# Will this change to a Trainium2 kernel pass its check?

The kernel runs 3 model parts in a row (beit, qwen317, starcoder3) on the 8 cores of one Trainium2 chip. It is written with Tile and Bass and kept as a source tree under src/, which a build step joins into one file. The check builds it, runs it in the instruction-level simulator with the race detector on, and compares the outputs with a reference. The source before the change passes.

## The change

~~~diff
--- a/src/beit/plan.py
+++ b/src/beit/plan.py
@@ -13,7 +13,7 @@
 ]
 FFN = [("fc", (128, 2, KT, 128), BF), ("hid", (128, 2, HID), BF), ("hidT", (128, 2, KH, 128), BF)]
 SEMS = ("c.x0", "c.x1", "c.x2", "c.x3", "c.x4", "c.xo", "c.pb", "l.dv", "l.pl", "l.act", "l.pe", "l.ev", "l.fold", "q.pe", "a.sc", "a.mx", "a.av", "a.dv", "a.t1", "a.me", "a.op", "o.pl")
-FAR = tuple(f"x.s{n}" for n in range(4)) + tuple(f"x.g{n}" for n in range(4)) + ("x.y0",)
+FAR = tuple(f"x.s{n}" for n in range(4)) + tuple(f"x.g{n}" for n in range(4)) + ("x.y0", "x.p0", "x.p1", "x.p2")
 def place(k):
     arena.place(k, WEIGHTS, arena.WA, arena.WB)
     for name, at, limit in (("fr", arena.AGX, arena.RSX), ("bs", arena.RSX, arena.PART)):
--- a/src/schedule.py
+++ b/src/schedule.py
@@ -1,6 +1,6 @@
 from src import setup
 from src.beit import down, ln_in, mid, mix, oproj, out, plan as beit, qkv, scores, up
-from src.common import arena, consts, order, stream, vectors
+from src.common import arena, consts, exchange, order, stream, vectors
 from src.common.core import ACTF
 from src.qwen317 import down as q_down, gate_up, ln_in as q_in, mid as q_mid, mix as q_mix, oproj as q_oproj, out as q_out
 from src.qwen317 import plan as qwen, qkv as q_qkv, scores as q_scores, tables
@@ -33,7 +33,11 @@
     first = stream.issue(k, first, qwen.loads_ffn(k, {0: [("a.op", 5), ("x.q1", 16)], 16: [("mm", 17), ("x.qf1", 16)]}), 4)
     stream.issue(k, first, star.loads(k, {0: [("mm", 23)], 26: [("mm", 26)]}), 5)
     consts.emit(k)
+    k.pool.wait_ge(k.s["c.dve"], 1)
+    probe(k, 0)
     beit_qkv(k)
+    k.pool.wait_ge(k.s["q.pe"], 5)
+    probe(k, 2)
     tables.emit(k)
     mid.prepare(k)
     beit_attention(k)
@@ -45,6 +49,10 @@
     for name, count in [("ys", 15), ("hs0", SENDS[0]), ("hs1", SENDS[1])] + [(f"ls{n}", 24 // 5 + (n < 24 % 5)) for n in range(5)]:
         k.pool.wait_ge(k.s[name], 16 * count)
 SENDS = (5, 5)
+def probe(k, n):
+    exchange.gather(k, k["fr2"][:, :, n * 16 : n * 16 + 16], k["warm"][:, 0:16], f"x.p{n}", "pp")
+    k.pool.wait_ge(k.s[f"x.p{n}"], 16)
+    k.pool.wait_ge(k.s["pp"], 16 * (n + 1))
 def beit_qkv(k):
     k.pe.wait_ge(k.s["c.dve"], 1)
     consts.busy(k, 12, k.ps[2][:, 512:1024])
@@ -65,6 +73,7 @@
     ln_in.normalize(k, 3)
     ln_in.stats(k, 4)
     ln_in.normalize(k, 4)
+    probe(k, 1)
     ln_in.turn(k, 2)
     ln_in.copy_out(k, 2)
     qkv.matmul(k, 1)
--- a/src/setup.py
+++ b/src/setup.py
@@ -17,7 +17,7 @@
         k.dram[name] = k.nc.dram_tensor(name + "_rows", [tokens, width], BF)
 def semaphores(k):
     order.alloc_far(k, beit.FAR + qwen.FAR + star.FAR)
-    order.alloc(k, order.SHARED + consts.SEMS + vectors.SEMS + beit.SEMS + qwen.SEMS + ("ys", "d.y0", "d.y1", "d.y2c0", "d.y2c1", "d.end"))
+    order.alloc(k, order.SHARED + consts.SEMS + vectors.SEMS + beit.SEMS + qwen.SEMS + ("ys", "pp", "d.y0", "d.y1", "d.y2c0", "d.y2c1", "d.end"))
     stream.alloc(k)
 def first_loads(k):
     vectors.load_columns(k, k.act)
~~~

## Review

The diff adds three probe gathers into fr2 and waits on the pool engine in src/schedule.py. Starting from that hunk: which calls surround the three probes?

~~~text
$ cat -n src/schedule.py | sed -n '1,80p'
1	from src import setup
2	from src.beit import down, ln_in, mid, mix, oproj, out, plan as beit, qkv, scores, up
3	from src.common import arena, consts, order, stream, vectors
4	from src.common.core import ACTF
5	from src.qwen317 import down as q_down, gate_up, ln_in as q_in, mid as q_mid, mix as q_mix, oproj as q_oproj, out as q_out
6	from src.qwen317 import plan as qwen, qkv as q_qkv, scores as q_scores, tables
7	from src.starcoder3 import down as s_down, ln_in as s_in, out as s_out, plan as star, up as s_up
8	def run(k):
9	    nc = k.nc
10	    with arena.slab(nc):
11	        setup.place(k)
12	        setup.semaphores(k)
13	        done = {}
14	        with k.tc.tile_critical(name="stack", done=done):
15	            body(k)
16	            order.finish(k, k.s["d.end"])
17	            for name in ("y0", "y1"):
18	                done[(k.s["d." + name], 1)] = [k.dram[name][:, :]]
19	            for j in range(2):
20	                done[(k.s[f"d.y2c{j}"], 1)] = [k[f"y2g{j}"][:]]
21	            done[(k.s["d.end"], 5)] = [t[:] for name, t in k.t.items() if not name.startswith("y2g")] + [p[:] for p in k.ps]
22	        for n, name in enumerate(("y0", "y1")):
23	            nc.sync.dma_start(out=k.outs[n][:, :], in_=k.dram[name][:, :], max_dma_last_dim=2048)
24	        for j in range(2):
25	            nc.sync.dma_start(out=k.outs[2][j * 128 : j * 128 + 128, :], in_=k[f"y2g{j}"][:])
26	def collected(k, name, far, pieces):
27	    k.pool.wait_ge(k.s[far], 16 * pieces)
28	    k.pool.sem_inc(k.s["d." + name], 1)
29	def body(k):
30	    first = setup.first_loads(k)
31	    first = stream.issue(k, first, beit.loads(k)[4:] + qwen.loads(k), 6)
32	    setup.later_loads(k)
33	    first = stream.issue(k, first, qwen.loads_ffn(k, {0: [("a.op", 5), ("x.q1", 16)], 16: [("mm", 17), ("x.qf1", 16)]}), 4)
34	    stream.issue(k, first, star.loads(k, {0: [("mm", 23)], 26: [("mm", 26)]}), 5)
35	    consts.emit(k)
36	    beit_qkv(k)
37	    tables.emit(k)
38	    mid.prepare(k)
39	    beit_attention(k)
40	    beit_ffn(k)
41	    qwen_attention(k)
42	    qwen_ffn(k)
43	    star_layer(k)
44	    collected(k, "y2c1", "x.y2c1", 3)
45	    for name, count in [("ys", 15), ("hs0", SENDS[0]), ("hs1", SENDS[1])] + [(f"ls{n}", 24 // 5 + (n < 24 % 5)) for n in range(5)]:
46	        k.pool.wait_ge(k.s[name], 16 * count)
47	SENDS = (5, 5)
48	def beit_qkv(k):
49	    k.pe.wait_ge(k.s["c.dve"], 1)
50	    consts.busy(k, 12, k.ps[2][:, 512:1024])
51	    consts.means(k)
52	    for i in range(3):
53	        ln_in.stats(k, i)
54	        ln_in.normalize(k, i)
55	    vectors.columns(k)
56	    ln_in.turn(k, 0)
57	    ln_in.biases(k)
58	    ln_in.stats(k, 3)
59	    for kt in range(8):
60	        ln_in.fold(k, kt)
61	    ln_in.copy_out(k, 0)
62	    ln_in.turn(k, 1)
63	    ln_in.copy_out(k, 1)
64	    qkv.matmul(k, 0)
65	    ln_in.normalize(k, 3)
66	    ln_in.stats(k, 4)
67	    ln_in.normalize(k, 4)
68	    ln_in.turn(k, 2)
69	    ln_in.copy_out(k, 2)
70	    qkv.matmul(k, 1)
71	    ln_in.turn(k, 3)
72	    ln_in.copy_out(k, 3)
73	    qkv.matmul(k, 2)
74	    ln_in.turn(k, 4)
75	    ln_in.copy_out(k, 4)
76	    qkv.matmul(k, 3)
77	    qkv.copy_out(k, 1)
78	    qkv.matmul(k, 4)
79	    qkv.copy_out(k, 0)
80	def beit_attention(k):
~~~

The diff names the tiles fr2 and warm and the function exchange.gather in its probe. Where does src/ place, write and read fr2 and warm, and where does it define and call exchange.gather?

~~~text
$ grep -rnE 'fr2|"fr"|"warm"|def gather|exchange\.gather|f"fr' src
src/starcoder3/ln_in.py:9:def gather(k, j, u, sends):
src/starcoder3/ln_in.py:12:    exchange.gather(k, k[f"sr{j}"][:], rows, f"x.s3g{j}", f"hs{u % 2}")
src/qwen317/ln_in.py:12:def gather(k, j, u, sends):
src/qwen317/ln_in.py:15:    exchange.gather(k, k[f"qr{j}"][:], rows, f"x.q{j}", f"hs{u % 2}")
src/qwen317/mid.py:15:def gather(k, j, u, sends):
src/qwen317/mid.py:18:    exchange.gather(k, k[f"qr{j}"][:], rows, f"x.qf{j}", f"hs{u % 2}")
src/common/consts.py:7:    ("ones", (1, 512), BF), ("mhalf", (128, 4), F32), ("warm", (128, 512), BF), ("tiny", (128, 8), F32),
src/common/consts.py:12:    for name, value in (("warm", 0.0), ("ident", 0.0), ("anti", 0.0), ("mask", 0.0), ("ones", 1.0), ("mhalf", -0.5)):
src/common/consts.py:30:        k.pe.matmul(out, k["warm"][:, 0:128], k["warm"][:], start=True, stop=True, skip_group_check=True)
src/common/exchange.py:7:def gather(k, every, mine, recv, sent):
src/beit/plan.py:19:    for name, at, limit in (("fr", arena.AGX, arena.RSX), ("bs", arena.RSX, arena.PART)):
src/beit/mid.py:36:def gather(k, n, u, sends):
src/beit/mid.py:39:    exchange.gather(k, k[f"fr{n}"][:], hs, f"x.g{n}", f"hs{u % 2}")
src/beit/up.py:11:    unfold.emit(k, k["fc"][:, slot], k[f"fr{u}"][:, :, at : at + 128], KT, f"x.g{u}", 16)
~~~

Set against the listing of schedule.py, the diff puts probe 0 ahead of beit_qkv, probe 1 between lines 67 and 68 and probe 2 after beit_qkv; the grep led to src/beit/plan.py:19, which places fr tiles from arena.AGX. Which shapes and offsets have fr2 and the other tiles placed in plan.py?

~~~text
$ cat -n src/beit/plan.py | sed -n '1,60p'
1	from src.beit.config import HEADS, HID, KH, KT, T, TILES, UNITS
2	from src.common import arena, stream
3	from src.common.core import BF, F32
4	WEIGHTS = [("b_wqkv", (128, 3, KT, 128), BF), ("b_wo", (128, 1024), BF), ("b_wup", (128, KT, HID), BF), ("b_wdn", (128, KH, 1024), BF)]
5	OWNED = [("xo", (128, TILES, 128), BF), ("xb", (128, TILES, 128), F32), ("y0", (128, TILES, 128), BF), ("bl", (128, 128), F32), ("bm", (128, 128), F32)]
6	FIRST = [
7	    ("x", (128, TILES, 1024), BF), ("xn", (128, 2, 1024), BF), ("hc", (128, TILES, KT, 128), BF), ("st12", (128, 2, 12), F32), ("mv2", (128, TILES, 2), F32),
8	    ("ve1", (128, TILES), F32), ("rs1", (128, TILES), F32), ("nm1", (128, TILES), F32), ("bcol", (128, 3), F32), ("bqs", (128, 1), F32),
9	]
10	ATTEND = [
11	    ("v", (128, TILES, 128), BF), ("qz", (128, HEADS, TILES, 128), BF), ("kT", (128, TILES, 128), BF), ("pb", (128, HEADS, 1152), BF), ("pt", (128, HEADS, T), BF),
12	    ("psum", (128, 2, HEADS), F32), ("rcp", (128, 2, HEADS), F32), ("mixn", (128, 2, 128), BF), ("mixT", (128, 2, 128), BF), ("nmax", (128, 2, HEADS), F32), ("p", (128, 2, HEADS, T), BF),
13	]
14	FFN = [("fc", (128, 2, KT, 128), BF), ("hid", (128, 2, HID), BF), ("hidT", (128, 2, KH, 128), BF)]
15	SEMS = ("c.x0", "c.x1", "c.x2", "c.x3", "c.x4", "c.xo", "c.pb", "l.dv", "l.pl", "l.act", "l.pe", "l.ev", "l.fold", "q.pe", "a.sc", "a.mx", "a.av", "a.dv", "a.t1", "a.me", "a.op", "o.pl")
16	FAR = tuple(f"x.s{n}" for n in range(4)) + tuple(f"x.g{n}" for n in range(4)) + ("x.y0",)
17	def place(k):
18	    arena.place(k, WEIGHTS, arena.WA, arena.WB)
19	    for name, at, limit in (("fr", arena.AGX, arena.RSX), ("bs", arena.RSX, arena.PART)):
20	        arena.place(k, [(f"{name}{n}", (128, 8, tiles * 128), BF) for n, (_, tiles) in enumerate(UNITS)], at, limit)
21	    arena.place(k, FIRST + ATTEND, arena.WD, arena.OWN)
22	    arena.place(k, FFN, arena.LIVE, arena.END)
23	def loads(k):
24	    i, out = k.ins, []
25	    for n, name in enumerate(("q", "k", "v")):
26	        out.append((k["b_wqkv"][:, n], i["beit_w_" + name].rearrange("(p k) n -> p k n", k=KT), None))
27	    out.append((k["b_wo"][:], i["beit_w_o"][:, :], None))
28	    up, down = i["beit_w_up"].rearrange("(k p) n -> p k n", p=128), i["beit_w_down"].rearrange("(k p) n -> p k n", p=128)
29	    return out + stream.blocks(k["b_wup"], up, KT, 4, HID) + stream.blocks(k["b_wdn"], down, KH, KH, 1024)
30	W_QKV, W_O, W_UP, W_DN, W_END = range(0, 3), 3, range(4, 8), range(8, 12), 12
~~~

plan.py lines 19-21 put fr0 onward at arena.AGX up to arena.RSX and FIRST plus ATTEND at arena.WD up to arena.OWN; the UNITS widths were not shown. Which byte offsets do those arena names have, and do AGX and the WD to OWN range overlap?

~~~text
$ cat -n src/common/arena.py | sed -n '1,60p'
1	from concourse import mybir
2	from src.common.core import BF, F32
3	KIB = 1024
4	CONST = 16512
5	WA = CONST + 17 * KIB
6	WB = WA + 24 * KIB
7	WC = WB + 24 * KIB
8	WD = WC + 12 * KIB
9	OWN = WD + 48 * KIB
10	AGX = OWN + 15 * KIB
11	RSX = AGX + 18 * KIB
12	PART = RSX + 16 * KIB
13	LIVE = PART + 10 * KIB
14	END = CONST + 207 * KIB + 512
15	def size(shape, dtype):
16	    n = 4 if dtype == F32 else 2
17	    for d in shape[1:]:
18	        n *= d
19	    return n
20	def place(k, table, at, limit):
21	    for name, shape, dtype in table:
22	        k.t[name] = k.nc.alloc_sbuf_tensor_at(name, list(shape), dtype, offset=at)
23	        at += -(-size(shape, dtype) // 32) * 32
24	        assert at <= limit, (name, at, limit)
25	    return at
26	def banks(k):
27	    k.ps = [k.nc.alloc_psum_tensor(f"pair{p}", [128, 1024], F32) for p in range(4)]
28	def turn_bank(k, n):
29	    return k.ps[3][:].bitcast(BF)[:, 0:n]
30	def own_bank(k, a, b):
31	    return k.ps[3][:, 512 + a : 512 + b]
32	def own_rows(k, a, b):
33	    return k.ps[3][:].bitcast(BF)[:, 1024 + a : 1024 + b]
34	def slab(nc):
35	    return nc.sbuf_tensor("arena", [128, END - CONST], mybir.dt.uint8)
~~~

The earlier grep put the definition of exchange.gather at src/common/exchange.py:7, with parameters every, mine, recv and sent. Which queue, buffers and semaphores does gather use?

~~~text
$ cat -n src/common/exchange.py | sed -n '1,50p'
1	SCATTER = "R (S t) (c j) -> S (c t) R j"
2	GATHER = "R p f -> S p R f"
3	COLLECT = "R (c t) j -> S (R t) (c j)"
4	FULL = 16
5	def scatter(k, slots, part, recv, sent):
6	    k.pool.remote_dma_broadcast_einops(slots, part, k.s[recv], k.s[sent], rearrange=SCATTER, sizes={"t": 16, "c": 8, "j": 128})
7	def gather(k, every, mine, recv, sent):
8	    k.pool.remote_dma_broadcast_einops(every, mine, k.s[recv], k.s[sent], repeat=GATHER)
9	def collect(k, rows, mine, recv, sent):
10	    k.pool.remote_dma_broadcast_einops(rows, mine, k.s[recv], k.s[sent], repeat=COLLECT, sizes={"t": 16, "c": 8, "j": 128})
~~~

arena.py puts AGX to RSX behind OWN and apart from the WD to OWN range, and exchange.py line 8 runs gather on k.pool with one send semaphore. Which other tables in src/ are placed at AGX or across it, and what are TILES and UNITS?

~~~text
$ grep -rnE 'arena\.[A-Z]+|^(T|TILES|UNITS|KT|HID|KH|HEADS)\b.*=|alloc_sbuf' src
src/starcoder3/config.py:3:KT, KH = 24, 6
src/starcoder3/plan.py:6:    arena.place(k, [("s_wup0", (128, SPLIT, HID), BF)], arena.WA, arena.WB)
src/starcoder3/plan.py:7:    arena.place(k, [("s_wup1", (128, KT - SPLIT, HID), BF)], arena.WC, arena.WD)
src/starcoder3/plan.py:8:    arena.place(k, [(f"s_wdn{h}", (128, KH, 1024), BF) for h in range(3)], arena.WD, arena.OWN)
src/starcoder3/plan.py:9:    arena.place(k, [(f"sr{j}", (128, 8, 384), BF) for j in range(CHUNKS)], arena.AGX, arena.RSX)
src/starcoder3/plan.py:10:    arena.place(k, [(f"ss{j}", (128, 8, 384), BF) for j in range(CHUNKS)], arena.RSX + 4 * arena.KIB, arena.PART)
src/starcoder3/plan.py:11:    arena.place(k, [(f"sc{j}", (128, KT, 128), BF) for j in range(CHUNKS)], arena.LIVE, arena.LIVE + 12 * arena.KIB)
src/starcoder3/plan.py:12:    arena.place(k, [(f"y2g{j}", (128, D), BF) for j in range(CHUNKS)], arena.LIVE, arena.LIVE + 12 * arena.KIB)
src/starcoder3/plan.py:13:    arena.place(k, [("y2", (128, CHUNKS, 384), BF), ("shid", (128, CHUNKS, 2, 384), BF)], arena.WB, arena.WC)
src/qwen317/config.py:3:KT, KH = 16, 6
src/qwen317/plan.py:15:    arena.place(k, ATTEND, arena.WC, arena.WD)
src/qwen317/plan.py:16:    arena.place(k, [("q_wqkv", (128, KT, 512), BF), ("q_wo", (128, HEADS, 2048), BF)], arena.WB, arena.WC)
src/qwen317/plan.py:17:    arena.place(k, [(f"q_w{n}{half}", (128, KT, HALF), BF) for half in range(2) for n in "gu"], arena.WD, arena.OWN)
src/qwen317/plan.py:18:    arena.place(k, [("q_wdn", (128, KH, 2048), BF)], arena.WB, arena.WC)
src/qwen317/plan.py:19:    at = arena.place(k, FFN, arena.LIVE + 8 * arena.KIB, arena.END)
src/qwen317/plan.py:20:    arena.place(k, [("qsil", (128, 2, HALF), BF)], at, arena.END)
src/qwen317/plan.py:21:    arena.place(k, [("qp", (128, CHUNKS, HEADS, 256), BF)], arena.RSX + 14 * arena.KIB, arena.PART)
src/qwen317/plan.py:22:    arena.place(k, [(f"qr{j}", (128, 8, 256), BF) for j in range(CHUNKS)], arena.AGX + 10 * arena.KIB, arena.RSX)
src/qwen317/plan.py:24:        arena.place(k, [(f"qs{j}", (128, 8, 256), BF)], arena.RSX + at * arena.KIB, arena.PART)
src/common/arena.py:22:        k.t[name] = k.nc.alloc_sbuf_tensor_at(name, list(shape), dtype, offset=at)
src/beit/config.py:1:T, D, HEADS, DH, HID = 640, 1024, 2, 64, 512
src/beit/config.py:2:TILES = 5
src/beit/config.py:3:KT, KH = 8, 4
src/beit/config.py:7:UNITS = ((3, 1), (4, 1), (0, 2), (2, 1))
src/beit/plan.py:18:    arena.place(k, WEIGHTS, arena.WA, arena.WB)
src/beit/plan.py:19:    for name, at, limit in (("fr", arena.AGX, arena.RSX), ("bs", arena.RSX, arena.PART)):
src/beit/plan.py:21:    arena.place(k, FIRST + ATTEND, arena.WD, arena.OWN)
src/beit/plan.py:22:    arena.place(k, FFN, arena.LIVE, arena.END)
src/setup.py:9:    at = arena.place(k, consts.TABLE + vectors.TABLE + qwen.TABLES, arena.CONST, arena.WA)
src/setup.py:10:    arena.place(k, beit.OWNED + qwen.OWNED + norms.TABLE, arena.OWN, arena.AGX)
src/setup.py:11:    arena.place(k, parts.TABLE, arena.PART, arena.LIVE)
~~~

The diff puts blocking pool waits on c.dve, q.pe and the x.p semaphores into the pool's order. Which lines of src/ give work to k.pool or gpsimd, and where do c.dve and q.pe rise?

~~~text
$ grep -rnE 'k\.pool|gpsimd|"c\.dve"|"q\.pe"|"l\.pl"' src
src/starcoder3/ln_in.py:11:    k.pool.wait_ge(k.s["ow.dv"], STEPS * (u + 1))
src/starcoder3/out.py:17:    k.pool.wait_ge(dv, d + 4)
src/qwen317/tables.py:7:    g, rot = k.pool, k.s["n.rot"]
src/qwen317/ln_in.py:14:    k.pool.wait_ge(k.s["ow.dv"], STEPS * (u + 1))
src/qwen317/mid.py:17:    k.pool.wait_ge(k.s["ow.dv"], STEPS * (u + 1))
src/qwen317/qkv.py:16:    v, p, dv, pl, act = k.dve, k.pool, k.s["n.dv"], k.s["n.pl"], k.s["n.act"]
src/qwen317/out.py:10:    k.pool.wait_ge(k.s["ow.dv"], STEPS * u + 2)
src/schedule.py:27:    k.pool.wait_ge(k.s[far], 16 * pieces)
src/schedule.py:28:    k.pool.sem_inc(k.s["d." + name], 1)
src/schedule.py:46:        k.pool.wait_ge(k.s[name], 16 * count)
src/schedule.py:49:    k.pe.wait_ge(k.s["c.dve"], 1)
src/common/parts.py:12:    k.pool.wait_ge(k.s[filled[0]], filled[1])
src/common/core.py:11:        self.pe, self.act, self.dve, self.pool, self.sp = tc.nc.tensor, tc.nc.scalar, tc.nc.vector, tc.nc.gpsimd, tc.nc.sync
src/common/order.py:12:    for eng in (k.pe, k.act, k.dve, k.pool, k.sp):
src/common/consts.py:4:SEMS = ("c.dve", "c.pool")
src/common/consts.py:11:    v, g, dv, pl = k.dve, k.pool, k.s["c.dve"], k.s["c.pool"]
src/common/consts.py:21:    v, dv = k.dve, k.s["c.dve"]
src/common/exchange.py:6:    k.pool.remote_dma_broadcast_einops(slots, part, k.s[recv], k.s[sent], rearrange=SCATTER, sizes={"t": 16, "c": 8, "j": 128})
src/common/exchange.py:8:    k.pool.remote_dma_broadcast_einops(every, mine, k.s[recv], k.s[sent], repeat=GATHER)
src/common/exchange.py:10:    k.pool.remote_dma_broadcast_einops(rows, mine, k.s[recv], k.s[sent], repeat=COLLECT, sizes={"t": 16, "c": 8, "j": 128})
src/common/norms.py:39:    i = k.pool.tensor_tensor(out=k["rstd"][:, 0:n], in0=k["ve"][:, 0:n], in1=k["mhalf"][:, 0:n], op=ALU.pow)
src/beit/plan.py:15:SEMS = ("c.x0", "c.x1", "c.x2", "c.x3", "c.x4", "c.xo", "c.pb", "l.dv", "l.pl", "l.act", "l.pe", "l.ev", "l.fold", "q.pe", "a.sc", "a.mx", "a.av", "a.dv", "a.t1", "a.me", "a.op", "o.pl")
src/beit/ln_in.py:16:    v, g, dv, pl, d = k.dve, k.pool, k.s["l.dv"], k.s["l.pl"], 4 * i
src/beit/ln_in.py:30:    after(a, k.s["l.pl"], 3 * i + 3).then_inc(k.s["l.act"], 1)
src/beit/mid.py:8:    g = k.pool
src/beit/mid.py:38:    k.pool.wait_ge(k.s["ow.dv"], STEPS * (u + 1))
src/beit/mid.py:41:    k.pool.tensor_tensor(out=xb, in0=xb, in1=wide(k["bm"], UNITS[n][1]), op=ALU.add).then_inc(k.s["o.pl"], 1)
src/beit/scores.py:14:        pe.wait_ge(k.s["c.dve"], FILLED)
src/beit/qkv.py:14:    t.then_inc(k.s["q.pe"], 1)
src/beit/qkv.py:20:    after(i, k.s["q.pe"], last + 1).then_inc(k.s["r0"], 1)
src/beit/qkv.py:22:    after(i, k.s["q.pe"], last + 1).then_inc(k.s["r0"], 1)
src/beit/qkv.py:24:    after(i, k.s["q.pe"], last + 1).then_inc(k.s["r1"], 2)
src/beit/qkv.py:25:    after(k.act.copy(out=k["v"][:, sel, :], in_=src(2)), k.s["q.pe"], last + 1).then_inc(k.s["r2"], 2)
src/beit/out.py:19:        k.pool.wait_ge(dv, STEPS * (u + 1))
src/beit/out.py:20:        k.pool.sem_inc(k.s["ow.pl"], 1)
src/beit/out.py:22:    k.pool.wait_ge(k.s["ow.dv"], STEPS * u + 2)
~~~

The UNITS widths make fr0 and fr1 2048 bytes each, so fr2 lies at AGX+4 KiB; the grep gave q.pe to src/beit/qkv.py:14. Open hazards are the q.pe wait blocking the pool, semaphore allocation, fr2 ordering and warm. How often does q.pe rise, and on what does each matmul wait?

~~~text
$ cat -n src/beit/qkv.py | sed -n '1,40p'
1	from src.beit.config import DH, KT, SCALE, TILES
2	from src.common.core import ACTF, ALU
3	from src.common.order import after
4	def matmul(k, i):
5	    pe, c = k.pe, slice(i % 2 * 512 + i // 2 * 128, i % 2 * 512 + i // 2 * 128 + 128)
6	    pe.wait_ge(k.s["l.ev"], i + 1)
7	    if i == 0:
8	        pe.wait_ge(k.s["l.fold"], 2 + KT)
9	    for n in range(3):
10	        for kt in range(KT):
11	            w, h = k["b_wqkv"][:, n, kt, :], k["hc"][:, i, kt, :]
12	            lhs, rhs = (w, h) if n < 2 else (h, w)
13	            t = pe.matmul(k.ps[n][:, c], lhs, rhs, start=kt == 0, stop=kt == KT - 1, skip_group_check=True)
14	    t.then_inc(k.s["q.pe"], 1)
15	def copy_out(k, odd):
16	    last = TILES - 1 if not odd else TILES - 2
17	    sel, w = slice(odd, TILES, 2), (TILES - odd + 1) // 2
18	    src = lambda n: k.ps[n][:, odd * 512 : odd * 512 + w * 128].rearrange("p (i t) -> p i t", t=128)
19	    i = k.act.activation(out=k["qz"][0:DH, 0, sel, :], in_=src(0)[0:DH], func=ACTF.Identity, bias=k["bqs"][0:DH, :], scale=SCALE)
20	    after(i, k.s["q.pe"], last + 1).then_inc(k.s["r0"], 1)
21	    i = k.dve.tensor_scalar(out=k["qz"][DH:128, 1, sel, :], in0=src(0)[DH:128], scalar1=SCALE, scalar2=k["bqs"][DH:128, :], op0=ALU.mult, op1=ALU.add)
22	    after(i, k.s["q.pe"], last + 1).then_inc(k.s["r0"], 1)
23	    i = k.dve.tensor_scalar(out=k["kT"][:, sel, :], in0=src(1), scalar1=k["bcol"][:, 1:2], scalar2=None, op0=ALU.add)
24	    after(i, k.s["q.pe"], last + 1).then_inc(k.s["r1"], 2)
25	    after(k.act.copy(out=k["v"][:, sel, :], in_=src(2)), k.s["q.pe"], last + 1).then_inc(k.s["r2"], 2)
~~~

The diff adds three far semaphores and pp through order.alloc_far and order.alloc; src/common/order.py holds the engine loop at line 12. How are these semaphores allocated and limited?

~~~text
$ cat -n src/common/order.py | sed -n '1,60p'
1	GE = "sem-ge"
2	RING = ("r0", "r1", "r2")
3	PARTS = 5
4	SHARED = RING + ("mm", "tp", "tb", "uf", "ow.pe", "ow.dv", "ow.pl") + tuple(f"ls{n}" for n in range(PARTS)) + ("hs0", "hs1")
5	def alloc(k, names):
6	    for n in names:
7	        k.s[n] = k.tc.alloc_semaphore(n.replace(".", "_"))
8	def alloc_far(k, names):
9	    for n in names:
10	        k.s[n] = k.tc.alloc_semaphore(n.replace(".", "_"), fresh=True)
11	def finish(k, semaphore):
12	    for eng in (k.pe, k.act, k.dve, k.pool, k.sp):
13	        eng.drain().then_inc(semaphore, 1)
14	def after(inst, sem, value):
15	    inst.wait_op(sem, value, GE)
16	    return inst
~~~

qkv.py line 14 raises q.pe once per matmul, five in schedule.py, each after l.ev and the first after l.fold; order.py shows fresh allocation but no limit. In src/beit/ln_in.py, named by the hunk: what raises l.ev and l.fold, and does any step up to there need a pool instruction behind a probe?

~~~text
$ grep -rnE '[a-z]' src/beit/ln_in.py
1:import concourse.bass as bass
2:from src.beit.config import EPS, KT, SCALE, TILES
3:from src.beit.plan import W_QKV
4:from src.common import stream
5:from src.common.core import ACTF, ALU, BF
6:from src.common.order import after
7:def load(k, queue, tiles):
8:    for i in tiles:
9:        queue.dma_start(out=k["x"][:, i, :], in_=k.ins["beit_x"][i * 128 : i * 128 + 128, :]).then_inc(k.s[f"c.x{i}"], 16)
10:def load_owned(k, queue):
11:    pid = queue.partition_id()
12:    x = k.ins["beit_x"].rearrange("(i t) (c j) -> c t i j", i=TILES, c=8)
13:    for c in range(8):
14:        queue.dma_start(out=k["xo"][c * 16 : c * 16 + 16, :, :], in_=x[c, bass.ds(pid * 16, 16), :, :]).then_inc(k.s["c.xo"], 16)
15:def stats(k, i):
16:    v, g, dv, pl, d = k.dve, k.pool, k.s["l.dv"], k.s["l.pl"], 4 * i
17:    st = k["st12"][:, i % 2, :]
18:    for n in range(2):
19:        after(v.bn_stats(out=st[:, n * 6 : n * 6 + 6], in_=k["x"][:, i, n * 512 : n * 512 + 512]), k.s[f"c.x{i}"], 16).then_inc(dv, 1)
20:    after(v.bn_aggr(out=k["mv2"][:, i, :], in_=st), dv, d + 2).then_inc(dv, 1)
21:    after(v.tensor_scalar(out=k["ve1"][:, i : i + 1], in0=k["mv2"][:, i, 1:2], scalar1=EPS, scalar2=None, op0=ALU.add), dv, d + 3).then_inc(dv, 1)
22:    nm, rs = k["nm1"][:, i : i + 1], k["rs1"][:, i : i + 1]
23:    after(g.tensor_scalar(out=nm, in0=k["mv2"][:, i, 0:1], scalar1=-1.0, scalar2=None, op0=ALU.mult), dv, d + 3).then_inc(pl, 1)
24:    after(g.tensor_tensor(out=rs, in0=k["ve1"][:, i : i + 1], in1=k["mhalf"][:, 0:1], op=ALU.pow), dv, d + 4).then_inc(pl, 1)
25:    after(g.tensor_tensor(out=nm, in0=nm, in1=rs, op=ALU.mult), pl, 3 * i + 2).then_inc(pl, 1)
26:def normalize(k, i):
27:    if i >= 2:
28:        k.act.wait_ge(k.s["l.pe"], i - 1)
29:    a = k.act.activation(out=k["xn"][:, i % 2, :], in_=k["x"][:, i, :], func=ACTF.Identity, bias=k["nm1"][:, i : i + 1], scale=k["rs1"][:, i : i + 1])
30:    after(a, k.s["l.pl"], 3 * i + 3).then_inc(k.s["l.act"], 1)
31:def turn(k, i):
32:    k.pe.wait_ge(k.s["l.act"], i + 1)
33:    if i >= 2:
34:        k.pe.wait_ge(k.s["l.ev"], i - 1)
35:    if i == 1:
36:        k.pe.wait_ge(k.s["l.fold"], 2)
37:    out = k.ps[3][:].bitcast(BF)[:, (i % 2) * 1024 : (i % 2) * 1024 + 1024]
38:    for kt in range(KT):
39:        t = k.pe.transpose(out[:, kt * 128 : kt * 128 + 128], k["xn"][:, i % 2, kt : 1024 : KT], k["ident"][:])
40:    t.then_inc(k.s["l.pe"], 1)
(65 lines in all)
~~~

ln_in.py lines 23-30 tie normalize to pool steps in stats; line 40 raises l.pe; the cut at line 40 left the writers of l.ev and l.fold unshown. Which names clash with x.p and pp, what fills warm under c.dve, and where do the scores read kT, pb and qz, tiles listed near the plan.py hunk?

~~~text
$ grep -rnE 'x\.p|"pp"|^FAR|FILLED|memset|name == |"l\.ev"|"l\.fold"|"kT"|"pb"|"qz"|pe\.wait_ge\(k\.s\["(r|c)' src
src/starcoder3/plan.py:4:FAR = ("x.s3g0", "x.s3g1", "x.s3s0h0", "x.s3s0h1", "x.s3s0h2", "x.s3s1h0", "x.s3s1h1", "x.s3s1h2", "x.y2c0", "x.y2c1")
src/qwen317/plan.py:13:FAR = ("x.q0", "x.q1", "x.qs0", "x.qs1", "x.qf0", "x.qf1", "x.y1")
src/schedule.py:49:    k.pe.wait_ge(k.s["c.dve"], 1)
src/common/consts.py:9:FILLED = 8
src/common/consts.py:13:        v.memset(k[name][:], value).then_inc(dv, 1)
src/common/consts.py:19:        v.memset(k["qz"][h * 64 : h * 64 + 64, 1 - h], 0.0).then_inc(dv, 1)
src/common/consts.py:25:    after(v.tensor_scalar(out=k["mean8"][:].rearrange("p (c t) -> p c t", t=16), in0=wide, scalar1=0.125, scalar2=None, op0=ALU.mult), dv, FILLED + 1).then_inc(dv, 1)
src/beit/mix.py:12:    pe.wait_ge(k.s["r2"], 2 * (READ + n))
src/beit/plan.py:11:    ("v", (128, TILES, 128), BF), ("qz", (128, HEADS, TILES, 128), BF), ("kT", (128, TILES, 128), BF), ("pb", (128, HEADS, 1152), BF), ("pt", (128, HEADS, T), BF),
src/beit/plan.py:15:SEMS = ("c.x0", "c.x1", "c.x2", "c.x3", "c.x4", "c.xo", "c.pb", "l.dv", "l.pl", "l.act", "l.pe", "l.ev", "l.fold", "q.pe", "a.sc", "a.mx", "a.av", "a.dv", "a.t1", "a.me", "a.op", "o.pl")
src/beit/plan.py:16:FAR = tuple(f"x.s{n}" for n in range(4)) + tuple(f"x.g{n}" for n in range(4)) + ("x.y0",)
src/beit/ln_in.py:34:        k.pe.wait_ge(k.s["l.ev"], i - 1)
src/beit/ln_in.py:36:        k.pe.wait_ge(k.s["l.fold"], 2)
src/beit/ln_in.py:45:    eng.wait_ge(k.s["l.ev"], i)
src/beit/ln_in.py:46:    after(copy(out=dst, in_=out), k.s["l.pe"], i + 1).then_inc(k.s["l.ev"], 1)
src/beit/ln_in.py:49:    pe.wait_ge(k.s["c.ga"], 32)
src/beit/ln_in.py:52:    pe.wait_ge(k.s["c.row"], 48)
src/beit/ln_in.py:58:    i.then_inc(k.s["l.fold"], 1)
src/beit/ln_in.py:59:    k.dve.wait_ge(k.s["l.fold"], 1)
src/beit/ln_in.py:61:    k.dve.tensor_copy(out=k["bcol"][:], in_=k.ps[3][:, 512:515]).then_inc(k.s["l.fold"], 1)
src/beit/ln_in.py:65:    after(i, k.s["l.fold"], 2).then_inc(k.s["l.fold"], 1)
src/beit/up.py:15:        k.pe.wait_ge(k.s["c.row2"], 32)
src/beit/scores.py:2:from src.common.consts import FILLED
src/beit/scores.py:12:        pe.wait_ge(k.s["c.pb"], 32)
src/beit/scores.py:13:        pe.wait_ge(k.s["c.pool"], 2)
src/beit/scores.py:14:        pe.wait_ge(k.s["c.dve"], FILLED)
src/beit/scores.py:15:    at, keys = 512 - 128 * i, k["kT"][:].rearrange("p i t -> p (i t)")
src/beit/scores.py:17:        pe.matmul(ps[:, a:b], k["qz"][:, head, i, :], keys[:, a:b], start=True, stop=False)
src/beit/scores.py:18:        last = pe.matmul(ps[:, a:b], k["anti"][:], k["pb"][:, head, at + a : at + b], start=False, stop=True)
src/beit/qkv.py:6:    pe.wait_ge(k.s["l.ev"], i + 1)
src/beit/qkv.py:8:        pe.wait_ge(k.s["l.fold"], 2 + KT)
src/beit/qkv.py:19:    i = k.act.activation(out=k["qz"][0:DH, 0, sel, :], in_=src(0)[0:DH], func=ACTF.Identity, bias=k["bqs"][0:DH, :], scale=SCALE)
src/beit/qkv.py:21:    i = k.dve.tensor_scalar(out=k["qz"][DH:128, 1, sel, :], in0=src(0)[DH:128], scalar1=SCALE, scalar2=k["bqs"][DH:128, :], op0=ALU.mult, op1=ALU.add)
src/beit/qkv.py:23:    i = k.dve.tensor_scalar(out=k["kT"][:, sel, :], in0=src(1), scalar1=k["bcol"][:, 1:2], scalar2=None, op0=ALU.add)
src/setup.py:34:        k.sp.dma_start(out=k["pb"][:, head, :], in_=src).then_inc(k.s["c.pb"], 16)
src/build.py:47:        self.prefix = "" if name == "src.main" else name.removeprefix("src.").replace(".", "_") + "__"
~~~

No line shows a name clash; consts.py line 13 fills warm in the list that begins with it, and scores.py lines 12-14 wait for c.pb, c.pool and c.dve. Left open: does lib/concourse limit semaphores, fresh allocation, or the size and in-flight number of remote broadcasts on one queue?

~~~text
$ grep -rnE 'def alloc_semaphore|fresh\b|def remote_dma_broadcast|out of semaphores|[Nn]o (more |free )semaphore|remote_dma.*(assert|raise|limit|at most)|(assert|raise).*(remote|semaphore|broadcast)' lib/concourse
(library or docs, not printed)
~~~

The last grep did not show a numeric limit: bass.py:811 declares the broadcast, tile_rust.pyi:748-749 declares a count of the ids that a fresh allocation can still take, without giving its size, and bacc.py:48-55 lists words from errors about running out of semaphore ids. Semaphore supply and broadcast limits stay open. Does the changed kernel pass its check?

## Verdict

1. The change adds three gathers of warm columns into fr2, with pool waits on c.dve, q.pe, x.p0-x.p2 and pp. No old wait is removed.
2. Memory: plan.py:19-20 and UNITS put fr2 at AGX + 2048 + 2048 bytes, 4096 bytes long, so it ends at AGX+8 KiB. qr starts at AGX+10 KiB (qwen317/plan.py:22). sr starts at AGX, but belongs to the later layer. FIRST and ATTEND end by OWN.
3. Source: consts.py:12-13 fills warm first on DVE, raising c.dve, so value 1 covers warm.
4. fr2 rewrite: the x.g2 gather follows on the same pool, after the x.p2 and pp waits; up.py:11 reads after x.g2. Whether pp covers remote completion was not read.
5. Deadlock: q.pe rises once per matmul (qkv.py:14), five times. Its waits l.ev and l.fold come from the LayerNorm, whose pool steps (ln_in.py:23-25) for stats 0-4 precede probe 2; c.pool is likely raised in consts.emit, ahead of probe 0. The waits in ln_in.py:49 and 52 on c.ga and c.row were not traced to their writers.
6. Counts: each x.p receives one gather, 16 as in up.py:11; pp grows by 16 and is waited on each time. The FAR lists show no clash.
7. Open: the supply of fresh semaphores and broadcast limits. This weighs most, but four more ids likely fit. The kernel likely passes.

Forecast: passes.

## The check

~~~text
tile_stack_beit_qwen317_starcoder3.py: 44 modules, 1316 lines
Relative error of output 0 in the simulator: 3.385e-03
Relative error of output 1 in the simulator: 4.868e-03
Relative error of output 2 in the simulator: 5.447e-03
1 passed
~~~

## What the pass rests on

The run passed with relative errors of 3.4e-03 to 5.4e-03, but does not show why. The probe reads warm, which consts.py line 13 fills on DVE. Looking at consts.py from that line: does any pool instruction in consts.emit already wait on c.dve ahead of probe 0?

~~~text
$ cat -n src/common/consts.py | sed -n '1,32p'
1	from src.common.core import ALU, AX, BF, F32
2	from src.common.order import after
3	MASKED = -(2.0**100)
4	SEMS = ("c.dve", "c.pool")
5	TABLE = [
6	    ("ident", (128, 128), BF), ("anti", (128, 128), BF), ("mask", (128, 128), BF), ("same", (128, 16), F32), ("mean8", (128, 128), F32),
7	    ("ones", (1, 512), BF), ("mhalf", (128, 4), F32), ("warm", (128, 512), BF), ("tiny", (128, 8), F32),
8	]
9	FILLED = 8
10	def emit(k):
11	    v, g, dv, pl = k.dve, k.pool, k.s["c.dve"], k.s["c.pool"]
12	    for name, value in (("warm", 0.0), ("ident", 0.0), ("anti", 0.0), ("mask", 0.0), ("ones", 1.0), ("mhalf", -0.5)):
13	        v.memset(k[name][:], value).then_inc(dv, 1)
14	    picks = [("ident", ALU.not_equal, 1.0, 0, [[-1, 128]]), ("anti", ALU.not_equal, 1.0, -127, [[1, 128]]), ("mask", ALU.is_ge, MASKED, 0, [[-1, 128]])]
15	    for n, (name, op, fill, base, pattern) in enumerate(picks):
16	        t = k[name][:]
17	        after(g.affine_select(out=t, in_=t, compare_op=op, fill=fill, base=base, pattern=pattern, channel_multiplier=1), dv, n + 2).then_inc(pl, 1)
18	    for h in range(2):
19	        v.memset(k["qz"][h * 64 : h * 64 + 64, 1 - h], 0.0).then_inc(dv, 1)
20	def means(k):
21	    v, dv = k.dve, k.s["c.dve"]
22	    ident = k["ident"][:].rearrange("p (c t) -> p t c", t=16)
23	    after(v.tensor_reduce(out=k["same"][:], in_=ident, axis=AX.X, op=ALU.add), k.s["c.pool"], 1).then_inc(dv, 1)
24	    wide = k["same"][:].unsqueeze(1).to_broadcast([128, 8, 16])
25	    after(v.tensor_scalar(out=k["mean8"][:].rearrange("p (c t) -> p c t", t=16), in0=wide, scalar1=0.125, scalar2=None, op0=ALU.mult), dv, FILLED + 1).then_inc(dv, 1)
26	def table(k, func):
27	    k.act.activation(out=k["tiny"][:, 0:1], in_=k["mhalf"][:, 0:1], func=func)
28	def busy(k, count, out):
29	    for _ in range(count):
30	        k.pe.matmul(out, k["warm"][:, 0:128], k["warm"][:], start=True, stop=True, skip_group_check=True)
~~~

consts.py line 17 shows pool instructions already waiting for c.dve 2 to 4 ahead of probe 0, so the added c.dve wait is likely redundant. The earlier lib grep pointed to bass.py:811; what do the received and the sent semaphore of a remote broadcast each promise?

~~~text
$ cat -n lib/concourse/bass.py | sed -n '811,885p'
(library or docs, not printed)
~~~

bass.py 811-846 pass remote_sem and local_sem on to a Rust parent and do not say what each promises. The parent's stub or the chip pages may: where is the meaning of local_sem, sent or remote write order described?

~~~text
$ grep -rnE 'local_sem|remote_sem|remote_dma_broadcast' docs
(library or docs, not printed)
~~~

What local_sem promises stays open, and pp is not tested here. A firmer support was read: ln_in.py lines 23-30 and 32 make PE depend on pool steps that stand ahead of the q.pe wait. Does the run stop when the q.pe wait alone moves ahead of beit_qkv?

The pool's wait for q.pe 5 stands behind beit_qkv, so the pool has already issued the stats of ln_in.py lines 23-25 for all five tiles. Those raise l.pl, line 30 turns it into l.act, and PE waits for l.act at line 32 ahead of the matmuls that raise q.pe. With the wait moved ahead of beit_qkv, the pool should wait for q.pe, PE for l.act and the activation engine for l.pl: a cycle, and the run should deadlock.

~~~diff
--- a/src/schedule.py
+++ b/src/schedule.py
@@ -35,8 +35,8 @@
     consts.emit(k)
     k.pool.wait_ge(k.s["c.dve"], 1)
     probe(k, 0)
+    k.pool.wait_ge(k.s["q.pe"], 5)
     beit_qkv(k)
-    k.pool.wait_ge(k.s["q.pe"], 5)
     probe(k, 2)
     tables.emit(k)
     mid.prepare(k)
~~~

Likely a deadlock in the simulator: the pool engine should wait for q_pe to reach 5, PE for l_act and the activation engine for l_pl; no output comparison should be reached.

~~~text
tile_stack_beit_qwen317_starcoder3.py: 44 modules, 1316 lines
E   concourse.bass_interp.DeadlockException: Deadlock detected!
Core 5 deadlocked waiting for Sem164 (l_act), sem=0 is_ge 1 in I-487
Core 5 deadlocked waiting for Sem163 (l_pl), sem=0 is_ge 3 in I-467
Core 5 deadlocked waiting for Sem167 (l_fold), sem=0 is_ge 1 in I-528
Core 5 deadlocked waiting for Sem175 (a_op), sem=0 is_ge 5 in I-311
Core 5 deadlocked waiting for Sem168 (q_pe), sem=0 is_ge 5 in I-444
(cores stuck: [0, 1, 2, 3, 4, 5, 6, 7]; every core's waits and its program are in check.log)
1 failed
~~~

## Why

In the changed src/schedule.py the pool's wait for q.pe 5 stands behind beit_qkv, so the pool's stats steps (src/beit/ln_in.py lines 23-25), which raise l.pl, come ahead of it. Line 30 waits for l.pl and raises l.act, PE waits for l.act at line 32, and src/beit/qkv.py line 14 raises q.pe once per matmul call behind that. The run with this one wait moved ahead of beit_qkv bears this out: it deadlocked, with q_pe, l_pl and l_act at 0 on waits for 5, 3 and 1. The runs do not isolate what keeps the fr2 writes, the warm reads or the x.p and pp counts safe.

In both versions that passed, no pool wait on q.pe stood ahead of the pool's stats steps in beit_qkv; the version with such a wait ahead of them deadlocked.

Read before the verdict: src/schedule.py:1-80, src/beit/plan.py:1-60, src/common/arena.py:1-60, src/common/exchange.py:1-50, src/beit/qkv.py:1-40, src/common/order.py:1-60.
